# Will this change to a Trainium2 kernel pass its check?

The kernel runs 3 model parts in a row (tinystar, lstm, stablelm) on the 8 cores of one Trainium2 chip. It is written with Tile and Bass and kept as a source tree under src/, which a build step joins into one file. The check builds it, runs it in the instruction-level simulator with the race detector on, and compares the outputs with a reference. The source before the change passes.

## The change

~~~diff
--- a/src/common/norm.py
+++ b/src/common/norm.py
@@ -1,17 +1,25 @@
 from contextlib import nullcontext
 from src.common import moves
-from src.common.types import Act, Alu
+from src.common.types import BF16, Act, Alu
+STATS = 6
+def features(t):
+    n = 2 * (t.shape[-1] - STATS)
+    wide = t.bitcast(BF16)
+    return wide[:, 0:n] if len(t.shape) == 2 else wide[:, :, 0:n]
+def beside(t):
+    n = t.shape[-1] - STATS
+    return t[:, n:] if len(t.shape) == 2 else t[:, :, n:]
 def stats(s, chunks, p, eps):
     for i, x in enumerate(chunks):
         s.dve.mark(s.lanes.nc.vector.bn_stats(p.st[:, i, :], x))
-    finish_stats(s, p, eps)
-def finish_stats(s, p, eps):
+    finish_stats(s, p, eps, p.st)
+def finish_stats(s, p, eps, t, view=None):
     nc = s.lanes.nc
     s.dve.wait_self()
-    s.dve.mark(nc.vector.bn_aggr(p.mv[:], p.st[:]))
+    s.dve.mark(nc.vector.bn_aggr(p.mv[:], t[:] if view is None else view))
     s.dve.wait_self()
     s.dve.mark(nc.vector.tensor_scalar(p.rstd[:], p.mv[:, 1:2], eps, None, Alu.add))
-    s.hand(s.dve, p.rstd, p.st, p.mv)
+    s.hand(s.dve, p.rstd, t, p.mv)
 def power(lanes, c, p, send=None):
     with lanes.tc.issue_after(send.ins) if send is not None else nullcontext():
         lanes.nc.gpsimd.tensor_tensor(p.rstd[:], p.rstd[:], c.minus_half[:], Alu.pow)
--- a/src/duet.py
+++ b/src/duet.py
@@ -35,13 +35,16 @@
             for n in steps:
                 project.rows(s, self.arena, self.c, self.ls, n, 7, s.act)
         return piece
+    def rows_beside(self, s):
+        project.rows(s, self.arena, self.c, self.ls, 1, 7, s.dve)
     def first_rows(self, n):
         def piece(s):
-            project.rows(s, self.arena, self.c, self.ls, n, 7, s.dve)
+            if n == 0:
+                project.rows(s, self.arena, self.c, self.ls, n, 7, s.dve)
             project.first_rows(s, self.arena, self.ls, n, 6)
         return piece
-    def statistics(self, s):
-        heads.statistics(s, self.sl)
+    def turned(self, s):
+        heads.turned(s, self.arena, self.c, self.sl)
     def own_columns(self, s):
         load.own_input(s, self.c, self.sl, self.own)
     def qkv(self, part):
@@ -74,19 +77,19 @@
             (self.second_drive, self.pump(3), self.drive(1, low), self.turn(6)),
             (self.drive(1, high), self.own_inputs, self.columns, self.pump(2), self.first_rows(0), self.drive(2, low), self.turn(2), self.decode.prepare),
             (self.first_rows(1), self.pump(2, behind=True), self.drive(2, high), self.turn(4)),
-            (self.statistics, self.drive(3, low + high)),
-            (self.own_columns, self.pump(2), self.qkv(0), self.qkv(1), self.rotate),
-            (self.pump(4), self.queries, self.own_rows(2, 3), self.scores(0), self.rows(0)),
-            (self.pump(4), self.own_rows(4, 5), self.scores(1), self.scores(2), self.rows(1), self.weigh(0), self.weigh(1), self.rows(2), self.spread(0), self.spread(1)),
-            (self.scores(3), self.rows(3), self.weigh(2), self.weigh(3), self.qkv(2), self.mixed(0), self.mixed(1), self.spread(2),
-             self.taken(0), self.finished(0), self.spread(3), self.own_rows(6), self.mixed(2), self.mixed(3)),
+            (self.turned, self.qkv(0), self.qkv(1), self.rotate),
+            (self.own_columns, self.pump(4), self.queries, self.drive(3, low + high), self.scores(0), self.rows(0), self.own_rows(2)),
+            (self.pump(4), self.scores(1), self.scores(2), self.rows(1), self.weigh(0), self.weigh(1), self.rows(2), self.spread(0), self.spread(1),
+             self.own_rows(3)),
+            (self.pump(2), self.scores(3), self.rows(3), self.weigh(2), self.weigh(3), self.mixed(0), self.spread(2), self.spread(3), self.own_rows(4)),
+            (self.qkv(2), self.mixed(1), self.taken(0), self.finished(0), self.own_rows(5, 6), self.mixed(2), self.mixed(3)),
         )
     def sends(self):
         ls, sl, out = self.ls, self.sl, self.outputs
-        first = lambda cores, *rows: [lambda: self.exchange.to_first(*(out.rows(ls, i) for i in rows), kept=[out.tokens(ls, *cores)])]
-        steps = [first((0, 1)), first((2, 3)), [lambda: self.exchange.gather(sl.x[:], ls.first[:])], first((4,)), first((5,), 0), first((6,)),
-                 first((7,), 1) + [lambda: out.store_rows(0)]]
-        return steps + [[out.store_tokens, lambda: out.store_rows(1)]]
+        first = lambda n, *rows: [lambda: self.exchange.to_first(*(out.rows(ls, i) for i in rows), kept=[out.tokens(ls, n)])]
+        store = lambda *ns: [lambda: out.store_tokens(*ns)]
+        return (first(0), first(1), [lambda: self.exchange.gather(sl.x[:], ls.first[:])], first(2) + store(0, 1), first(3), first(4, 0) + store(2, 3),
+                first(5) + [lambda: out.store_rows(0)], store(4, 5))
     def run(self, outputs):
         self.outputs = outputs
         lanes, arena, c, ls, sl = self.lanes, self.arena, self.c, self.ls, self.sl
@@ -97,11 +100,13 @@
             load.small(s, self.ins, sl, self.vectors)
             self.keys.turn(s, 6)
         for n, (pieces, sends) in enumerate(zip(self.pieces(), self.sends())):
-            steps.run(lanes, arena, c, ls, n, self.exchange, pieces, sends)
-            if n == 3:
+            steps.run(lanes, arena, c, ls, n, self.exchange, pieces, sends, self.rows_beside if n == 2 else None)
+            if n == 2:
+                with Section(lanes, "statistics") as s:
+                    heads.statistics(s, sl)
                 norm.power(lanes, c, sl, self.exchange.cc.last_trigger)
                 with Section(lanes, "centre") as s:
-                    heads.turned(s, arena, c, sl)
+                    heads.centre(s, sl)
         with Section(lanes, "mix") as s:
             self.taken(1)(s)
             self.finished(1)(s)
@@ -110,11 +115,11 @@
             self.exchange.gather(sl.mixall[half][:].rearrange("p r u b -> p r (u b)"), sl.mixt[half][:].rearrange("p u b -> p (u b)"))
         output.run(lanes, arena, sl, 0)
         output.run(lanes, arena, sl, 1)
-        rows = [outputs.rows(ls, i) for i in (2, 3)]
+        rows = [outputs.rows(ls, i) for i in (1, 2, 3)]
         last = [(sl.y2all[half][part], sl.y2[half][part], lambda r, half=half, part=part: sl.y2all[half][part, r, :], range(8))
                 for half, part in enumerate((slice(0, 64), slice(64, 128)))]
-        self.exchange.to_first(rows[0], last[0], rows[1], last[1], settle=ls.y0[:])
-        for i in (2, 3):
+        self.exchange.to_first(*rows, *last, settle=ls.y0[:])
+        for i in (1, 2, 3):
             outputs.store_rows(i)
         for half in range(2):
             outputs.store_last(sl.y2all[half], half)
--- a/src/lstm/plan.py
+++ b/src/lstm/plan.py
@@ -1,4 +1,5 @@
 from src.common.types import BF16, F32, P
+from src.common.norm import STATS
 from src.lstm.config import AHEAD, FT, HID, KT, PER, SEQS, STEPS
 class Plan:
     def inputs(self, n, k):
@@ -31,5 +32,5 @@
         self.h0 = [keys.take(f"ls_h0{i}", [SEQS, HID // 2], BF16) for i in range(2)]
         late = arena.region("ring", skip=62 * 1024)
         self.c0 = late.take("ls_c0", [SEQS, P], BF16)
-        self.first = late.take("ls_first", [P, P], BF16)
+        self.first = late.take("ls_first", [P, P // 2 + STATS], F32)
 
--- a/src/lstm/project.py
+++ b/src/lstm/project.py
@@ -1,5 +1,6 @@
 import concourse.bass as bass
 from src.common import moves
+from src.common.norm import beside, features
 from src.common.types import P
 from src.lstm.config import AHEAD, FT, KT, PER, SEQS
 FIRST = (slice(0, SEQS), slice(SEQS, P))
@@ -31,7 +32,10 @@
     ps = arena.bank(bank)[part, 0:P]
     s.claim(s.pe, bank, ("rows", n))
     n = s.pe.mark(nc.tensor.matmul(ps, lhsT=p.natural[:, 0:part.stop - part.start], rhs=p.y1[0][:, n, :], start=True, stop=True))
-    s.give(bank, s.dve, moves.copy_after(s, s.dve, p.first[part, :], ps, (s.pe, n)))
+    out = p.first[part, :]
+    s.give(bank, s.dve, moves.copy_after(s, s.dve, features(out), ps, (s.pe, n)))
+    s.dve.wait_self()
+    s.dve.mark(nc.vector.bn_stats(beside(out), features(out)))
     s.hand(s.pe, p.y1[0])
     s.done(s.pe, p.natural, arena.pairs[bank // 2])
     s.hand(s.dve, p.first)
--- a/src/lstm/steps.py
+++ b/src/lstm/steps.py
@@ -1,29 +1,31 @@
 from src.common.order import Section
 from src.common.warm import warm
 from src.lstm import cell
-def run(lanes, arena, c, p, n, exchange, pieces, after):
+from src.lstm.config import OUT
+def run(lanes, arena, c, p, n, exchange, pieces, after, beside=None):
     i, t = divmod(n, 2)
     with Section(lanes, f"step{n}") as s:
         s.early(s.pe, arena.pairs[i % 2])
         s.early(s.act, p.gate, p.prod, arena.pairs[i % 2])
         s.early(s.dve, p.gate, p.prod, *p.cell, p.send[t])
+        state = p.state[n - 1] if n else p.h0t
         if n == 0:
             for q in cell.ORDER:
-                cell.back(s, arena, p, 0, 0, q, p.h0t)
+                cell.back(s, arena, p, 0, 0, q, state)
             warm(s, arena, 4, c.ident[:], p.w_back[:, 0, :], 8)
             s.done(s.pe, c.ident)
-            def add(q):
+        def add(q):
+            if q == OUT and beside:
+                beside(s)
+            if n == 0:
                 cell.drive(s, arena, c, p, 0, (q,), (0,))
                 return s.pe.n
-            state = p.h0t
-        else:
-            state = p.state[n - 1]
-            add = lambda q: s.pe.mark(cell.back(s, arena, p, i, t, q, state))
+            return s.pe.mark(cell.back(s, arena, p, i, t, q, state))
         cell.advance(s, arena, p, i, t, add)
         s.give(p.w_back.name, s.pe)
-        s.done(s.pe, p.w_back, arena.pairs[i % 2])
-        s.done(s.pe, state)
+        s.done(s.pe, p.w_back, state, arena.pairs[i % 2])
         s.sp.wait(s.dve, s.dve.n)
+        lanes.nc.sync.nop()
         for piece in pieces:
             piece(s)
     exchange.gather(p.state[n][:], p.send[t][:])
--- a/src/outputs.py
+++ b/src/outputs.py
@@ -1,20 +1,24 @@
 from src.common.types import BF16, P
 from src.lstm.config import SEQS, STEPS
 from src.tinystar.config import D
+TOKENS = ((0, 1), (2, 3), (4,), (5,), (6,), (7,))
 class Outputs:
     def __init__(self, nc, outs, pid):
         self.nc, self.outs, self.pid = nc, outs, pid
-        self.y0 = nc.dram_tensor("y0all", [P, 8, D], BF16)
+        self.y0 = {cores: nc.dram_tensor(f"y0all{cores[0]}", [P, len(cores), D], BF16) for cores in TOKENS}
         self.y1 = [nc.dram_tensor(f"y1all{i}", [SEQS, 2, 8 * P], BF16) for i in range(STEPS // 2)]
     def buffers(self):
-        return [self.y0[:, :, :], *(t[:, :, :] for t in self.y1)]
-    def tokens(self, ls, *cores):
-        return self.y0[:, cores[0]:cores[-1] + 1, :], ls.y0[:], lambda r: self.y0[:, r, :], cores
+        return [t[:, :, :] for t in (*self.y0.values(), *self.y1)]
+    def tokens(self, ls, n):
+        cores = TOKENS[n]
+        return self.y0[cores][:, :, :], ls.y0[:], lambda r: self.y0[cores][:, r - cores[0], :], cores
     def rows(self, ls, i):
         return self.y1[i][:, :, :], ls.y1[i][:], lambda r: self.y1[i][:, :, r * P:(r + 1) * P], range(8)
-    def store_tokens(self):
-        self.nc.sync.dma_start(out=self.outs[0].rearrange("(i c) d -> i c d", c=8), in_=self.y0[:, :, :], max_dma_last_dim=512,
-                               cond=self.pid < 1)
+    def store_tokens(self, *ns):
+        for n in ns:
+            cores = TOKENS[n]
+            rows = self.outs[0].rearrange("(i c) d -> i c d", c=8)[:, cores[0]:cores[-1] + 1, :]
+            self.nc.sync.dma_start(out=rows, in_=self.y0[cores][:, :, :], max_dma_last_dim=512, cond=self.pid < 1)
     def store_rows(self, i):
         for t in range(2):
             first = (2 * i + t) * SEQS
--- a/src/schedule.py
+++ b/src/schedule.py
@@ -33,7 +33,7 @@
         for load in loads:
             load.over(slots[slot])
     return [*first, *second[:3], w_back, w_in, h0a, h0b, b_in, w_own, *second[3:], c0, *values[:2], *keys[:12], *w_q, *keys[12:15], *w_v, *w_k,
-            keys[15], *values[2:12], *w_o, *values[12:]]
+            keys[15], *values[2:8], *values[10:12], *w_o, *values[8:10], *values[12:]]
 def run(tc, ins, outs):
     nc = tc.nc
     arena, lanes = Arena(nc), Lanes(tc, DMAS)
--- a/src/stablelm/attend.py
+++ b/src/stablelm/attend.py
@@ -18,7 +18,7 @@
         s.done(s.dve, self.p.qx, *self.p.px)
     def scores(self, s, g):
         nc, p, bank = self.nc, self.p, SCORES[g]
-        s.claim(s.pe, bank)
+        s.claim(s.pe, bank, ("gates", bank // 2))
         ps = self.arena.bank(bank)[:, 0:P].rearrange("p (h b) -> p h b", b=PER)
         for keys in p.keys[PARTS * g:PARTS * (g + 1)]:
             s.claim(s.pe, ("turned", keys.name))
--- a/src/stablelm/heads.py
+++ b/src/stablelm/heads.py
@@ -4,17 +4,17 @@
 TURNED = (range(0, 5), range(5, 8))
 def twice(h):
     return (*TURNED[h], *(8 + k for k in TURNED[h]))
-def halves(p):
-    x = p.x[:].rearrange("b r n -> b (r n)")
-    return [x[:, h * 512:(h + 1) * 512] for h in range(2)]
 def statistics(s, p):
-    norm.stats(s, halves(p), p, EPS)
-    s.hand(s.dve, p.x)
+    norm.finish_stats(s, p, EPS, p.x, norm.beside(p.x[:]))
+def centre(s, p):
+    out, x = p.xn[:].rearrange("p (r n) -> p r n", n=P), norm.features(p.x[:])
+    for h in range(2):
+        norm.centre(s, out[:, 4 * h:4 * h + 4], x[:, 4 * h:4 * h + 4], p)
+    s.done(s.dve, p.mv, p.rstd, p.xn, p.x)
 def turned(s, arena, c, p):
-    ready = [norm.centre(s, p.xn[:, h * 512:(h + 1) * 512], x, p) for h, x in enumerate(halves(p))]
-    s.done(s.dve, p.mv, p.rstd, p.xn, p.x)
     for h, lane in enumerate((s.dve, s.act)):
-        n = norm.turn(s, c, 6 + h, arena.bank16(6 + h), [p.xn[:, k * P:(k + 1) * P] for k in TURNED[h]], max(ready))
+        s.claim(s.pe, 6 + h)
+        n = moves.turn(s, c, arena.bank16(6 + h), [p.xn[:, k * P:(k + 1) * P] for k in TURNED[h]])
         lane.wait(s.pe, n)
         scaled(s, lane, arena, p, h)
     s.done(s.pe, p.xn, c.ident, arena.pairs[3])
--- a/src/stablelm/load.py
+++ b/src/stablelm/load.py
@@ -1,4 +1,5 @@
 import concourse.bass as bass
+from src.common import norm
 from src.common.stream import Load, split
 from src.common.types import P, Alu
 from src.stablelm.config import CHUNK, E, GROUPS, KT, OWN, PER
@@ -38,6 +39,6 @@
     halves = (slice(0, KT // 2), slice(KT // 2, KT))
     return [[Load(t, *split(t[:, ks], view(name, ks), 4)) for ks in halves] for t, name in zip((*p.w, p.w_o), "qkvo")]
 def own_input(s, c, p, lane):
-    src = p.x[:].rearrange("b (q r) n -> b q (r n)", r=2)[:, bass.ds(c.pid % 4, 1), :]
-    s.load(lane, p.xown[:], src.rearrange("b q n -> b (q n)"), p.xown, p.x)
+    src = norm.features(p.x[:]).rearrange("b (q r) n -> b q r n", r=2)[:, bass.ds(c.pid % 4, 1)]
+    s.load(lane, p.xown[:].rearrange("b (r n) -> b r n", r=2), src.rearrange("b q r n -> b (q r) n"), p.xown, p.x)
 
--- a/src/stablelm/plan.py
+++ b/src/stablelm/plan.py
@@ -1,4 +1,5 @@
 from src.common.types import BF16, F32, P
+from src.common.norm import STATS
 from src.stablelm.config import BATCH, CHUNK, GROUPS, HALF, HEADS, KT, OWN, PER, ROT, RUN
 KB = 1024
 VALUES = (("ring", 45 * KB), ("ring", 18 * KB), ("ring", 27 * KB), ("ring", 36 * KB), ("raw", 0), ("ring", 0), ("keys", 0), ("keys", 8 * KB))
@@ -22,9 +23,8 @@
         places = [(name, skip + at) for name, skip in VALUES for at in (0, 4 * KB)]
         self.values = [arena.region(name, skip=skip).take(f"sl_v{i}", [P, CHUNK, RUN], BF16) for i, (name, skip) in enumerate(places)]
         early = arena.region("act")
-        self.x = early.take("sl_x", [P, 8, P], BF16)
+        self.x = early.take("sl_x", [P, 8, P // 2 + STATS], F32)
         self.xown = early.take("sl_xown", [P, OWN], BF16)
-        self.st = early.take("sl_st", [P, 2, 6], F32)
         self.mv = early.take("sl_mv", [P, 2], F32)
         self.rstd = early.take("sl_rstd", [P, 1], F32)
         self.stat = early.take("sl_stat", [P, 8, GROUPS], F32)
--- a/src/tinystar/ffn.py
+++ b/src/tinystar/ffn.py
@@ -43,7 +43,7 @@
     awake(4)
     s.pe.wait(s.dve, s.dve.n)
     awake(2)
-    norm.finish_stats(s, p, EPS)
+    norm.finish_stats(s, p, EPS, p.st)
     s.pe.wait(s.dve, s.dve.n)
     awake(2)
 def up(s, arena, p, l, weights, side, counts):
~~~

## Review

The change moves statistics, centring, pumps and row projections between steps, and alters tiles x and first. How do claim, give, hand, done, early and wait in src/common/order.py order accesses?

~~~text
$ cat -n src/common/order.py | sed -n '1,76p'
1	class Lane:
2	    def __init__(self, engine, sem):
3	        self.engine, self.sem, self.n, self.seen = engine, sem, 0, {}
4	    def mark(self, inst, by=1):
5	        inst.then_inc(self.sem, by)
6	        self.n += by
7	        return self.n
8	    def wait(self, other, n):
9	        if n > self.seen.get(other, 0):
10	            self.engine.wait_ge(other.sem, n)
11	            self.seen[other] = n
12	    def wait_self(self):
13	        self.wait(self, self.n)
14	class Lanes:
15	    def __init__(self, tc, dmas):
16	        nc = tc.nc
17	        self.tc, self.nc = tc, nc
18	        self.spare = [tc.alloc_semaphore(f"dma{i}") for i in range(dmas)]
19	        self.pe = Lane(nc.tensor, tc.alloc_semaphore("lane_pe"))
20	        self.act = Lane(nc.scalar, tc.alloc_semaphore("lane_act"))
21	        self.dve = Lane(nc.vector, tc.alloc_semaphore("lane_dve"))
22	        self.pool = Lane(nc.gpsimd, tc.alloc_semaphore("lane_pool"))
23	        self.sp = Lane(nc.sync, None)
24	        self.dmas = []
25	    def dma(self):
26	        lane = Lane(None, self.spare.pop(0))
27	        self.dmas.append(lane)
28	        return lane
29	class Section:
30	    def __init__(self, lanes, name):
31	        self.lanes, self.name, self.keys, self.credits, self.arrivals = lanes, name, {}, {}, {}
32	        self.ends, self.hands, self.banks = {}, [], {}
33	        self.pe, self.act, self.dve, self.pool, self.sp = lanes.pe, lanes.act, lanes.dve, lanes.pool, lanes.sp
34	    def _all(self):
35	        return [self.pe, self.act, self.dve, self.pool, self.sp, *self.lanes.dmas]
36	    def __enter__(self):
37	        for lane in self._all():
38	            lane.n, lane.seen = 0, {}
39	        self.guard = self.lanes.tc.tile_critical(name=self.name, done=self.keys)
40	        self.guard.__enter__()
41	        return self
42	    def done(self, lane, *tensors):
43	        self.banks.update({(lane, t.name): (lane.n, t) for t in tensors if t.name.startswith("banks")})
44	        self.ends.setdefault(lane, {}).update((t.name, t) for t in tensors if not t.name.startswith("banks"))
45	    def hand(self, lane, *tensors, skip=0):
46	        self.hands.append((lane, lane.n + skip, tensors))
47	    def alone(self, c, lane, *tensors):
48	        self.hand(lane, *tensors)
49	        lane.mark(lane.engine.copy(c.spark[:], c.minus_half[:]) if lane is self.act else lane.engine.engine_nop())
50	    def early(self, lane, *tensors):
51	        lane.engine.clobber_nop([lane.engine.lower_ap(t[:]) for t in tensors])
52	    def give(self, what, lane, n=None):
53	        self.credits.setdefault(what, []).append((lane, lane.n if n is None else n))
54	    def claim(self, lane, *what):
55	        for one in what:
56	            for other, n in self.credits.pop(one, ()):
57	                lane.wait(other, n)
58	    def arrived(self, lane, tensor):
59	        for dma, n in self.arrivals.get(tensor.name, ()):
60	            lane.wait(dma, n)
61	    def load(self, lane, out, in_, *tensors, engine=None, run=None):
62	        cap = {"max_dma_last_dim": run} if run else {}
63	        n = lane.mark((engine or self.lanes.nc.sync).dma_start(out=out, in_=in_, **cap), 16)
64	        if tensors:
65	            self.done(lane, *tensors)
66	        return n
67	    def __exit__(self, *args):
68	        if args[0] is None:
69	            for (lane, _), (n, bank) in self.banks.items():
70	                self.keys.setdefault((lane.sem, n), []).append(bank[:])
71	            for lane, n, tensors in self.hands:
72	                self.keys.setdefault((lane.sem, min(n, lane.n)), []).extend(t[:] for t in tensors)
73	            for lane in self._all():
74	                if lane.n:
75	                    self.keys.setdefault((lane.sem, lane.n), []).extend(t[:] for t in self.ends.get(lane, {}).values())
76	        return self.guard.__exit__(*args)
~~~

src/common/order.py wipes seen counts per Section at lines 37 to 38. In src/stablelm/heads.py, what do statistics, turned, project and rotate claim and hand over?

~~~text
$ cat -n src/stablelm/heads.py | sed -n '1,80p'
1	from src.common import moves, norm
2	from src.common.types import P, Alu, Axis
3	from src.stablelm.config import BATCH, E, EPS, GROUPS, HEADS, KT, OWN, PER, ROT
4	TURNED = (range(0, 5), range(5, 8))
5	def twice(h):
6	    return (*TURNED[h], *(8 + k for k in TURNED[h]))
7	def halves(p):
8	    x = p.x[:].rearrange("b r n -> b (r n)")
9	    return [x[:, h * 512:(h + 1) * 512] for h in range(2)]
10	def statistics(s, p):
11	    norm.stats(s, halves(p), p, EPS)
12	    s.hand(s.dve, p.x)
13	def turned(s, arena, c, p):
14	    ready = [norm.centre(s, p.xn[:, h * 512:(h + 1) * 512], x, p) for h, x in enumerate(halves(p))]
15	    s.done(s.dve, p.mv, p.rstd, p.xn, p.x)
16	    for h, lane in enumerate((s.dve, s.act)):
17	        n = norm.turn(s, c, 6 + h, arena.bank16(6 + h), [p.xn[:, k * P:(k + 1) * P] for k in TURNED[h]], max(ready))
18	        lane.wait(s.pe, n)
19	        scaled(s, lane, arena, p, h)
20	    s.done(s.pe, p.xn, c.ident, arena.pairs[3])
21	def scaled(s, lane, arena, p, h):
22	    ps = arena.bank16(6 + h)
23	    for k in twice(h):
24	        i = k % 8 - TURNED[h][0]
25	        norm.scale(s, lane, p.ht[:, k, :], ps[:, i * P:(i + 1) * P], p.vec[:, k:k + 1], p.vec[:, KT + k:KT + k + 1])
26	    s.give(6 + h, lane)
27	    s.give(("ht", h), lane)
28	    s.done(lane, p.ht, p.vec, arena.pairs[3])
29	def project(s, arena, c, p, n):
30	    nc = s.lanes.nc
31	    bank, cols = 6 + n % 2, slice(n * OWN, (n + 1) * OWN)
32	    s.claim(s.pe, bank)
33	    ps = arena.bank(bank)[:, 0:OWN]
34	    for h in range(2):
35	        s.claim(s.pe, ("ht", h))
36	        for k in twice(h):
37	            nc.tensor.matmul(ps, lhsT=p.ht[:, k, :], rhs=p.w[n][:, k, :], start=k == 0, stop=False)
38	    k = s.pe.mark(nc.tensor.matmul(ps, lhsT=c.ones[:, 0:P], rhs=p.bias[:, cols], start=False, stop=True))
39	    s.give(p.w[n].name, s.pe, k)
40	    lane = s.dve if n % 2 else s.act
41	    s.give(bank, lane, moves.copy_after(s, lane, p.qkv[:, cols], ps, (s.pe, k)))
42	    s.give("qkv", lane)
43	    s.hand(s.pe, p.ht)
44	    s.done(s.pe, p.w[n], p.bias, c.ones, arena.pairs[3])
45	    s.done(lane, p.qkv, arena.pairs[3])
46	def rotate(s, p):
47	    nc = s.lanes.nc
48	    x = p.qkv[:, 0:2 * OWN].rearrange("p (h t r) -> p h t r", h=2 * HEADS, r=ROT)[:, :, 0:2, :]
49	    a, b = (p.rot[:, i, :].rearrange("p (h t r) -> p h t r", t=2, r=ROT) for i in range(2))
50	    s.claim(s.dve, "qkv")
51	    s.dve.wait_self()
52	    s.dve.mark(nc.vector.tensor_tensor(a, x, p.cs[:, 0:2, :].unsqueeze(1).to_broadcast([P, 2 * HEADS, 2, ROT]), Alu.mult))
53	    for t in range(2):
54	        one = p.cs[:, 2 + t:3 + t, :].to_broadcast([P, 2 * HEADS, ROT])
55	        s.dve.mark(nc.vector.tensor_tensor(b[:, :, t, :], x[:, :, 1 - t, :], one, Alu.mult))
56	    s.dve.wait_self()
57	    n = s.dve.mark(nc.vector.tensor_tensor(x, a, b, Alu.add))
58	    s.dve.wait_self()
59	    q, k = p.qkv[:, 0:OWN], p.qkv[:, OWN:2 * OWN]
60	    s.dve.mark(nc.vector.tensor_tensor(k, q, k, Alu.mult))
61	    s.dve.wait_self()
62	    s.dve.mark(nc.vector.tensor_reduce(p.stat[:, 7, :], k.rearrange("p (h e) -> p h e", e=E), axis=Axis.X, op=Alu.add))
63	    moves.copy_after(s, s.act, p.qd[:], q, (s.dve, n))
64	    s.done(s.dve, p.qkv, p.rot, p.cs, p.stat)
65	    s.done(s.act, p.qkv, p.qd)
66	def regroup(s, p, ps, values, out, picks, rows=slice(0, P)):
67	    nc, n = s.lanes.nc, rows.stop - rows.start
68	    spread = p.conv[:, picks, 0:n].rearrange("p (c j) -> p c j", j=PER)
69	    cols = n // PER
70	    first = rows.start // PER
71	    wide = values[:, first:first + cols].unsqueeze(2).to_broadcast([P, cols, PER])
72	    k = s.dve.mark(nc.vector.tensor_tensor(spread, wide, p.place[:].unsqueeze(1).to_broadcast([P, cols, PER]), Alu.mult))
73	    s.pe.wait(s.dve, k)
74	    k = s.pe.mark(nc.tensor.matmul(ps[rows, 0:GROUPS], lhsT=p.conv[:, picks, 0:n], rhs=p.quarter[:], start=True, stop=True))
75	    k = moves.copy_after(s, s.dve, out[rows], ps[rows, 0:GROUPS], (s.pe, k))
76	    s.done(s.pe, p.conv, p.quarter)
77	    s.done(s.dve, p.conv, p.place, p.stat)
78	    return k
79	def spread(s, arena, c, p, decode):
80	    ps = arena.bank16(6)[:, 0:2 * P]
~~~

Which bytes do the tiles x, xown, mv, rstd and values take in src/stablelm/plan.py?

~~~text
$ cat -n src/stablelm/plan.py | sed -n '1,55p'
1	from src.common.types import BF16, F32, P
2	from src.stablelm.config import BATCH, CHUNK, GROUPS, HALF, HEADS, KT, OWN, PER, ROT, RUN
3	KB = 1024
4	VALUES = (("ring", 45 * KB), ("ring", 18 * KB), ("ring", 27 * KB), ("ring", 36 * KB), ("raw", 0), ("ring", 0), ("keys", 0), ("keys", 8 * KB))
5	class Plan:
6	    def __init__(self, arena):
7	        const = arena.region("const", skip=14 * KB + 512)
8	        self.rows = const.take("sl_rows", [2 * KT, P], BF16)
9	        self.vec = const.take("sl_vec", [P, 2 * KT], F32)
10	        self.bias = const.take("sl_bias", [P, 3 * OWN], BF16)
11	        self.cs16 = const.take("sl_cs16", [P, 4, ROT], BF16)
12	        self.cs = const.take("sl_cs", [P, 4, ROT], F32)
13	        self.stack = const.take("sl_stack", [P, OWN // HEADS], BF16)
14	        self.place = const.take("sl_place", [P, PER], F32)
15	        self.quarter = const.take("sl_quarter", [P, GROUPS], F32)
16	        self.w = [arena.region("ring", skip=skip * KB).take(f"sl_w{n}", [P, KT, OWN], BF16) for n, skip in (("q", 0), ("k", 9), ("v", 54))]
17	        self.w_o = arena.region("ring", skip=9 * KB).take("sl_w_o", [P, KT, OWN], BF16)
18	        keys = arena.region("keys")
19	        self.keys = [keys.take(f"sl_k{i}", [P, CHUNK, P, 2], BF16) for i in range(BATCH // CHUNK)]
20	        keys = arena.region("keys", skip=P)
21	        self.raw = [keys.take(f"sl_raw{i}", [P, CHUNK, RUN], BF16) for i in range(BATCH // CHUNK)]
22	        places = [(name, skip + at) for name, skip in VALUES for at in (0, 4 * KB)]
23	        self.values = [arena.region(name, skip=skip).take(f"sl_v{i}", [P, CHUNK, RUN], BF16) for i, (name, skip) in enumerate(places)]
24	        early = arena.region("act")
25	        self.x = early.take("sl_x", [P, 8, P], BF16)
26	        self.xown = early.take("sl_xown", [P, OWN], BF16)
27	        self.st = early.take("sl_st", [P, 2, 6], F32)
28	        self.mv = early.take("sl_mv", [P, 2], F32)
29	        self.rstd = early.take("sl_rstd", [P, 1], F32)
30	        self.stat = early.take("sl_stat", [P, 8, GROUPS], F32)
31	        self.ht = arena.region("act", skip=26112).take("sl_ht", [P, KT, P], BF16)
32	        early = arena.region("act", skip=26112 + 4 * KB)
33	        self.qkv = early.take("sl_qkv", [P, 3 * OWN], F32)
34	        self.rot = early.take("sl_rot", [P, 2, 8 * 2 * ROT], F32)
35	        self.qd = early.take("sl_qd", [P, OWN], BF16)
36	        self.qx = early.take("sl_qx", [P, 2, HEADS, BATCH], BF16)
37	        assert early.at <= arena.region("act", skip=36 * KB).at
38	        late = arena.region("act", skip=8 * KB)
39	        self.y2all = [late.take(f"sl_y2all{i}", [P, 8, OWN], BF16) for i in range(2)]
40	        self.xn = arena.region("act", skip=43904).take("sl_xn", [P, HALF], BF16)
41	        dead = arena.region("const", skip=2 * KB)
42	        self.scores = dead.take("sl_scores", [P, GROUPS, P], F32)
43	        self.back = dead.take("sl_back", [P, GROUPS, P], BF16)
44	        self.weights = dead.take("sl_weights", [P, GROUPS, P], BF16)
45	        self.px = [dead.take(f"sl_px{g}", [P, 2, 8, PER], BF16) for g in range(GROUPS)]
46	        self.conv = dead.take("sl_conv", [P, 2, P], F32)
47	        assert dead.at <= arena.region("const", skip=11 * KB).at
48	        late = arena.region("act", skip=16 * KB)
49	        self.m1 = late.take("sl_m1", [P, HEADS, P], BF16)
50	        self.mix32 = late.take("sl_mix32", [P, OWN], F32)
51	        self.mixb = late.take("sl_mixb", [P, OWN], BF16)
52	        self.mixt = [late.take(f"sl_mixt{i}", [P, 2, P // 2], BF16) for i in range(2)]
53	        self.y2 = [late.take(f"sl_y2{i}", [P, OWN], BF16) for i in range(2)]
54	        late = arena.region("act", skip=3 * KB)
55	        self.mixall = [late.take(f"sl_mixall{i}", [P, 8, 2, P // 2], BF16) for i in range(2)]
~~~

src/stablelm/plan.py line 25 starts sl_x in region act, with sl_mixall from 3 KB by line 54. Where does the order of streamed loads lie in src/schedule.py?

~~~text
$ cat -n src/schedule.py | sed -n '1,52p'
1	from src.common.arena import Arena
2	from src.common.consts import Consts
3	from src.common.exchange import Exchange
4	from src.common.order import Lanes
5	from src.common.stream import RING, Stream, split
6	from src.duet import Duet
7	from src.outputs import Outputs
8	from src.lstm import load as lstm_load
9	from src.lstm import start as lstm_start
10	from src.lstm.config import STEPS
11	from src.lstm.plan import Plan as LstmPlan
12	from src.stablelm import load as stablelm_load
13	from src.stablelm.keys import Keys
14	from src.stablelm.plan import Plan as StablelmPlan
15	from src.tinystar import layers as tinystar
16	from src.tinystar import load as tinystar_load
17	from src.tinystar.plan import Plan as TinystarPlan
18	SENDS = 2 + 2 * 2 + 2 + STEPS + 6 + 1 + STEPS // 2 + 2 + 2 + 1
19	DMAS = RING + 5
20	def all_loads(ins, c, ts, ls, sl):
21	    first, second = tinystar_load.loads(ins, ts, 0), tinystar_load.loads(ins, ts, 1)
22	    keys = stablelm_load.cache(sl.raw, ins["stablelm_k_past"], lambda out, src: split(out, src, 4))
23	    values = stablelm_load.cache(sl.values, ins["stablelm_v_past"], lambda out, src: split(out, src, 4))
24	    w_q, w_k, w_v, w_o = stablelm_load.weights(ins, sl)
25	    slots = ts.slots.tensors
26	    for i, load in enumerate(values[12:]):
27	        load.over(sl.keys[i])
28	    for i, slot in ((0, 5), (2, 2), (4, 3), (6, 4)):
29	        for load in values[i:i + 2]:
30	            load.over(slots[slot])
31	    w_back, w_in, h0a, h0b, c0, b_in, w_own = lstm_load.loads(ins, c, ls)
32	    for slot, loads in ((0, w_q), (1, w_k), (6, (c0, *w_v))):
33	        for load in loads:
34	            load.over(slots[slot])
35	    return [*first, *second[:3], w_back, w_in, h0a, h0b, b_in, w_own, *second[3:], c0, *values[:2], *keys[:12], *w_q, *keys[12:15], *w_v, *w_k,
36	            keys[15], *values[2:12], *w_o, *values[12:]]
37	def run(tc, ins, outs):
38	    nc = tc.nc
39	    arena, lanes = Arena(nc), Lanes(tc, DMAS)
40	    ts, ls, sl = TinystarPlan(arena), LstmPlan(arena), StablelmPlan(arena)
41	    stream = Stream(lanes)
42	    def first(s, c):
43	        tinystar_load.first(s, ins, c, ts, lanes.dma())
44	    c = Consts(lanes, arena, first, (*ts.rows, ls.b_in, sl.bias))
45	    outputs = Outputs(nc, outs, c.pid)
46	    stream.add(all_loads(ins, c, ts, ls, sl))
47	    keys, vectors = Keys(sl), [lanes.dma() for _ in range(2)]
48	    buffers = [*(t[:] for t in (*ts.kvall, *ts.htx, ts.partx, *ls.xt, *ls.state, sl.x, *sl.mixall, *sl.y2all)), *outputs.buffers()]
49	    with Exchange(tc, SENDS, buffers) as exchange:
50	        hand_over = lambda s, ready: lstm_start.turned(s, arena, c, ls, ready)
51	        tinystar.run(lanes, arena, c, ts, stream, exchange, ins, vectors, ls.y0, hand_over, keys)
52	        Duet(lanes, arena, c, ls, sl, keys, stream, exchange, ins, vectors[0]).run(outputs)
~~~

In src/lstm/cell.py, when is add called for the OUT quarter, and which waits stand around it?

~~~text
$ cat -n src/lstm/cell.py | sed -n '1,58p'
1	from src.common.types import P, Act, Alu
2	from src.lstm.config import CELL, FORGET, FT, IN, KT, OUT, SEQS
3	ORDER = (FORGET, IN, CELL, OUT)
4	def gate(arena, i, t, q):
5	    bank = t if q in (FORGET, CELL) else 1 - t
6	    return arena.bank(2 * (i % 2) + bank)[:, q * SEQS:(q + 1) * SEQS]
7	def fold(s, p):
8	    both = p.w_in[:, 0:2, :]
9	    s.dve.mark(s.lanes.nc.vector.tensor_tensor(both, both, p.w_in[:, FT:KT, :], Alu.add))
10	    s.hand(s.dve, p.w_in)
11	def drive(s, arena, c, p, i, quarters, steps=(0, 1)):
12	    nc = s.lanes.nc
13	    s.claim(s.pe, ("gates", i % 2))
14	    for q in quarters:
15	        for t in steps:
16	            out = gate(arena, i, t, q)
17	            for k in range(FT):
18	                nc.tensor.matmul(out, lhsT=p.w_in[:, k, q * P:(q + 1) * P], rhs=p.inputs(2 * i + t, k), start=i > 0 and q == IN and k == 0, stop=False,
19	                                 skip_group_check=True)
20	            last = nc.tensor.matmul(out, lhsT=p.b_in[:, q * P:(q + 1) * P], rhs=c.ones[:, 0:SEQS], start=False, stop=False, skip_group_check=True)
21	    s.pe.mark(last)
22	    s.done(s.pe, p.w_in, p.b_in, *(p.xt[min(2 * i + t, 1)] for t in steps), c.ones, arena.pairs[i % 2])
23	def back(s, arena, p, i, t, q, state):
24	    for k in range(KT):
25	        last = s.lanes.nc.tensor.matmul(gate(arena, i, t, q), lhsT=p.w_back[:, k, q * P:(q + 1) * P], rhs=state[:, k, :],
26	                                        start=i + t == 0 and q in (FORGET, IN) and k == 0, stop=k == KT - 1, skip_group_check=True)
27	    return last
28	def advance(s, arena, p, i, t, add):
29	    nc = s.lanes.nc
30	    old, new = p.cell[t], p.cell[1 - t]
31	    over = {CELL: FORGET, OUT: IN}
32	    read = {}
33	    for q in ORDER:
34	        if q in over:
35	            s.pe.wait(s.act, read[over[q]])
36	        s.act.wait(s.pe, add(q))
37	        read[q] = s.act.mark(nc.scalar.activation(p.gate[:, q, :], gate(arena, i, t, q), Act.Tanh, scale=1.0 if q == CELL else 0.5))
38	        if q == FORGET:
39	            s.dve.wait(s.act, read[q])
40	            s.dve.mark(nc.vector.scalar_tensor_tensor(p.prod[:, 1, :], p.gate[:, q, :], 1.0, old[:], Alu.add, Alu.mult))
41	        if q == CELL:
42	            s.dve.wait(s.act, read[q])
43	            s.dve.mark(nc.vector.scalar_tensor_tensor(p.prod[:, 0, :], p.gate[:, IN, :], 1.0, p.gate[:, q, :], Alu.add, Alu.mult))
44	            s.dve.wait_self()
45	            summed = s.dve.mark(nc.vector.tensor_tensor(p.prod[:, 1, :], p.prod[:, 0, :], p.prod[:, 1, :], Alu.add))
46	    s.give(("gates", i % 2), s.act)
47	    s.done(s.act, arena.pairs[i % 2])
48	    s.act.wait(s.dve, summed)
49	    n = s.act.mark(nc.scalar.activation(p.prod[:, 0, :], p.prod[:, 1, :], Act.Tanh, scale=0.5))
50	    s.dve.wait(s.act, read[OUT])
51	    s.dve.mark(nc.vector.tensor_scalar(p.gate[:, OUT, :], p.gate[:, OUT, :], 0.5, 0.5, Alu.mult, Alu.add))
52	    s.dve.wait_self()
53	    s.dve.mark(nc.vector.tensor_scalar(new[:], p.prod[:, 1, :], 0.5, None, Alu.mult))
54	    s.dve.wait(s.act, n)
55	    s.hand(s.act, p.gate, p.prod)
56	    s.dve.mark(nc.vector.tensor_tensor(p.send[t][:], p.gate[:, OUT, :], p.prod[:, 0, :], Alu.mult))
57	    s.hand(s.dve, p.send[t])
58	    s.hand(s.dve, p.gate, p.prod, *p.cell, skip=1)
~~~

Which bytes do state, y1, natural, h0t, c0 and first take in src/lstm/plan.py?

~~~text
$ cat -n src/lstm/plan.py | sed -n '1,34p'
1	from src.common.types import BF16, F32, P
2	from src.lstm.config import AHEAD, FT, HID, KT, PER, SEQS, STEPS
3	class Plan:
4	    def inputs(self, n, k):
5	        src = self.xt[0] if n == 0 else self.xt[1]
6	        return src[:].rearrange("p r (n f b) -> p n f r b", f=FT, b=PER)[:, max(n - 1, 0), k]
7	    def __init__(self, arena):
8	        early = arena.region("act", skip=3072)
9	        self.xt = [early.take(f"ls_xt{i}", [P, 8, n * FT * PER], BF16) for i, n in enumerate(AHEAD)]
10	        act = arena.region("act", skip=12 * 1024)
11	        self.state = [act.take(f"ls_state{i}", [P, KT, SEQS], BF16) for i in range(STEPS)]
12	        h0t = act.at
13	        self.h0t = act.take("ls_h0t", [P, KT, SEQS], BF16)
14	        self.xown = arena.place("ls_xown", [P, STEPS, SEQS], BF16, h0t)
15	        act = arena.region("act", skip=36 * 1024)
16	        self.send = [act.take(f"ls_send{i}", [P, SEQS], BF16) for i in range(2)]
17	        self.cell = [act.take(f"ls_cell{i}", [P, SEQS], F32) for i in range(2)]
18	        self.gate = act.take("ls_gate", [P, 4, SEQS], F32)
19	        self.prod = act.take("ls_prod", [P, 2, SEQS], F32)
20	        self.xsend = act.take("ls_xsend", [P, STEPS, FT, PER], BF16)
21	        self.y1 = [act.take(f"ls_y1{i}", [SEQS, 2, P], BF16) for i in range(4)]
22	        self.y0 = arena.region("act", skip=46080).take("y0", [P, FT * P], BF16)
23	        const = arena.region("const", skip=11 * 1024)
24	        self.w_own = const.take("ls_w_own", [P, KT, P], BF16)
25	        self.b_in = const.take("ls_b_in", [P, 5 * P], BF16)
26	        self.natural = const.take("ls_natural", [SEQS, SEQS], BF16)
27	        raw = arena.region("raw")
28	        self.w_in = raw.take("ls_w_in", [P, KT, 4 * P], BF16)
29	        self.w_back = raw.take("ls_w_back", [P, KT, 4 * P], BF16)
30	        keys = arena.region("keys", skip=60 * 1024 + P)
31	        self.h0 = [keys.take(f"ls_h0{i}", [SEQS, HID // 2], BF16) for i in range(2)]
32	        late = arena.region("ring", skip=62 * 1024)
33	        self.c0 = late.take("ls_c0", [SEQS, P], BF16)
34	        self.first = late.take("ls_first", [P, P], BF16)
~~~

What do scores, rows, weigh and spread claim in src/stablelm/attend.py?

~~~text
$ cat -n src/stablelm/attend.py | sed -n '1,78p'
1	from src.common import moves
2	from src.common.types import P, Act, Alu, Axis
3	from src.stablelm.config import CHUNK, E, HEADS, OWN, PARTS, PER, SCALE
4	from src.stablelm.heads import regroup
5	SCORES = MIX = (4, 5, 0, 1)
6	class Decode:
7	    def __init__(self, nc, arena, c, p):
8	        self.nc, self.arena, self.c, self.p = nc, arena, c, p
9	        self.counts = {}
10	    def note(self, s, lane, *key):
11	        self.counts.setdefault((s, *key), []).append((lane, lane.n))
12	    def follow(self, s, lane, *key):
13	        for other, n in self.counts.get((s, *key), ()):
14	            lane.wait(other, n)
15	    def prepare(self, s):
16	        for t in (self.p.qx, *self.p.px):
17	            s.dve.mark(self.nc.vector.memset(t[:], 0.0))
18	        s.done(s.dve, self.p.qx, *self.p.px)
19	    def scores(self, s, g):
20	        nc, p, bank = self.nc, self.p, SCORES[g]
21	        s.claim(s.pe, bank)
22	        ps = self.arena.bank(bank)[:, 0:P].rearrange("p (h b) -> p h b", b=PER)
23	        for keys in p.keys[PARTS * g:PARTS * (g + 1)]:
24	            s.claim(s.pe, ("turned", keys.name))
25	        self.follow(s, s.pe, "queries")
26	        for b in range(g * PER, (g + 1) * PER):
27	            keys = p.keys[b // CHUNK]
28	            for t in range(2):
29	                last = nc.tensor.matmul(ps[:, :, b % PER], lhsT=keys[:, b % CHUNK, :, t], rhs=p.qx[:, t, :, b], start=b % PER + t == 0,
30	                                        stop=b % PER + t == PER, skip_group_check=True)
31	        s.pe.mark(last)
32	        self.note(s, s.pe, "scored", g)
33	        for keys in p.keys[PARTS * g:PARTS * (g + 1)]:
34	            s.give(keys.name, s.pe)
35	        s.done(s.pe, p.qx, self.arena.pairs[bank // 2], *p.keys[PARTS * g:PARTS * (g + 1)])
36	    def turned_scores(self, g):
37	        return self.arena.bank(SCORES[g])[:, P:2 * P]
38	    def rows(self, s, *groups):
39	        p, counts = self.p, []
40	        for g in groups:
41	            self.follow(s, s.act, "scored", g)
42	            counts.append(moves.copy(s, s.act, p.scores[:, g, :], self.arena.bank(SCORES[g])[:, 0:P]))
43	            s.done(s.act, p.scores, self.arena.pairs[SCORES[g] // 2])
44	        for g, n in zip(groups, counts):
45	            s.pe.wait(s.act, n)
46	            s.pe.mark(self.nc.tensor.transpose(self.turned_scores(g), p.scores[:, g, :], self.c.ident32[:]))
47	            self.note(s, s.pe, "rows", g)
48	            s.done(s.pe, p.scores, self.arena.pairs[SCORES[g] // 2], self.c.ident32)
49	    def weigh(self, s, g):
50	        nc, p, pair = self.nc, self.p, self.arena.pairs[SCORES[g] // 2]
51	        col = lambda i: p.stat[:, i, g:g + 1]
52	        self.follow(s, s.dve, "rows", g)
53	        s.dve.mark(nc.vector.reduce_max(col(1), self.turned_scores(g), axis=Axis.X))
54	        s.dve.wait_self()
55	        n = s.dve.mark(nc.vector.tensor_scalar(col(1), col(1), col(0), -SCALE, Alu.max, Alu.mult))
56	        s.act.wait(s.dve, n)
57	        s.act.mark(nc.scalar.activation(p.weights[:, g, :], self.turned_scores(g), Act.Exp, bias=col(1), scale=SCALE, accum_out=col(3)))
58	        s.act.mark(nc.scalar.activation(col(2), col(0), Act.Exp, bias=col(1), scale=SCALE))
59	        s.give(SCORES[g], s.act)
60	        self.note(s, s.act, "weighed", g)
61	        s.done(s.dve, p.stat, pair)
62	        s.done(s.act, p.stat, p.weights, pair)
63	    def spread(self, s, g):
64	        nc, p = self.nc, self.p
65	        col = lambda i: p.stat[:, i, g:g + 1]
66	        self.follow(s, s.dve, "weighed", g)
67	        s.dve.mark(nc.vector.tensor_tensor(col(4), col(3), col(2), Alu.add))
68	        s.dve.wait_self()
69	        s.dve.mark(nc.vector.reciprocal(col(4), col(4)))
70	        s.dve.wait_self()
71	        s.dve.mark(nc.vector.tensor_scalar(p.weights[:, g, :], p.weights[:, g, :], col(4), None, Alu.mult))
72	        s.dve.mark(nc.vector.tensor_tensor(col(5), col(2), col(4), Alu.mult))
73	        s.dve.wait_self()
74	        s.dve.mark(nc.vector.transpose(p.back[:, g, :], p.weights[:, g, :]))
75	        s.dve.wait_self()
76	        src = p.back[:, g, :].rearrange("p (r s b) -> p r s b", r=2, s=2)
77	        out = p.px[g][:].rearrange("p r (h s) b -> p h r s b", s=2)
78	        s.act.wait(s.dve, s.dve.n)
~~~

What do lines 79 to 143 of src/stablelm/attend.py wait for and give?

~~~text
$ cat -n src/stablelm/attend.py | sed -n '79,143p'
79	        for h in range(HEADS):
80	            rows = slice(h * PER, (h + 1) * PER)
81	            moves.copy(s, s.dve if h < 2 else s.act, out[rows, h], src[rows])
82	        for lane in (s.act, s.dve):
83	            self.note(s, lane, "spread", g)
84	            s.done(lane, p.stat, p.weights, p.back, p.px[g])
85	    def mix(self, s, g):
86	        nc, p, bank = self.nc, self.p, MIX[g]
87	        s.claim(s.pe, bank)
88	        self.follow(s, s.pe, "spread", g)
89	        ps = self.arena.bank(bank)[:, 0:8 * PER]
90	        for b in range(g * PER, (g + 1) * PER):
91	            values, at = p.values[b // CHUNK], b % PER * 8
92	            s.arrived(s.pe, values)
93	            for pair in range(2):
94	                last = nc.tensor.matmul(ps[:, at:at + 8], lhsT=values[:, b % CHUNK, pair * P:(pair + 1) * P], rhs=p.px[g][:, pair, :, b % PER],
95	                                        start=at == 0 and pair == 0, stop=b % PER == PER - 1 and pair == 1, skip_group_check=True)
96	        s.pe.mark(last)
97	        self.note(s, s.pe, "mixed", g)
98	        s.done(s.pe, p.px[g], self.arena.pairs[bank // 2], *p.values[PARTS * g:PARTS * (g + 1)])
99	    def take(self, s, g):
100	        p, pair = self.p, self.arena.pairs[MIX[g] // 2]
101	        src = self.arena.bank(MIX[g])[:, 0:8 * PER].rearrange("p (b h s) -> p s h b", h=HEADS, s=2)
102	        for t, lane in enumerate((s.act, s.dve)):
103	            rows = slice(t * E, (t + 1) * E)
104	            self.follow(s, lane, "mixed", g)
105	            moves.copy(s, lane, p.m1[rows, :, g * PER:(g + 1) * PER], src[rows, t])
106	            self.note(s, lane, "taken", g)
107	            s.give(MIX[g], lane)
108	            s.done(lane, p.m1, pair)
109	    def new_weights(self, s, half):
110	        rows = slice(half * 64, half * 64 + 64)
111	        for g in (2 * half, 2 * half + 1):
112	            self.follow(s, s.dve, "spread", g)
113	        s.dve.wait_self()
114	        s.claim(s.pe, 6)
115	        s.give(6, s.dve, regroup(s, self.p, self.arena.bank(6), self.p.stat[:, 5, :], self.p.stat[:, 6, :], half, rows))
116	    def finish(self, s, half):
117	        nc, p = self.nc, self.p
118	        rows = slice(half * 64, half * 64 + 64)
119	        for g in (2 * half, 2 * half + 1):
120	            self.follow(s, s.pe, "taken", g)
121	        s.claim(s.pe, 2 + half)
122	        ps = self.arena.bank(2 + half)[rows, 0:OWN]
123	        for h in range(HEADS):
124	            last = nc.tensor.matmul(ps[:, h * E:(h + 1) * E], lhsT=p.m1[:, h, rows], rhs=p.stack[:], start=h == 0, stop=h == 3, skip_group_check=True)
125	        n = s.pe.mark(last)
126	        s.done(s.pe, self.arena.pairs[1])
127	        heads = lambda t: t.rearrange("p (h e) -> p h e", e=E)
128	        new = heads(p.qkv[rows, 2 * OWN:])
129	        s.claim(s.dve, "qkv")
130	        s.dve.wait_self()
131	        s.dve.mark(nc.vector.tensor_tensor(heads(p.mix32[rows, :]), new, p.stat[rows, 6, :].unsqueeze(2).to_broadcast([64, HEADS, E]), Alu.mult))
132	        s.dve.wait_self()
133	        s.dve.wait(s.pe, n)
134	        n = s.dve.mark(nc.vector.tensor_tensor(p.mixb[rows, :], p.mix32[rows, :], ps, Alu.add))
135	        s.done(s.dve, self.arena.pairs[1])
136	        s.claim(s.pe, 7)
137	        s.pe.wait(s.dve, n)
138	        out = self.arena.bank16(7)[:, 0:P]
139	        n = moves.turn(s, self.c, out, [p.mixb[rows, u * P:(u + 1) * P] for u in range(2)], rows)
140	        s.give(7, s.dve, moves.copy_after(s, s.dve, p.mixt[half][:].rearrange("p u b -> p (u b)"), out, (s.pe, n)))
141	        s.done(s.pe, p.m1, p.stack, p.mixb, self.c.ident, self.arena.pairs[3])
142	        s.alone(self.c, s.dve, p.mixt[half])
143	        s.done(s.dve, p.mix32, p.mixb, p.stat, p.qkv, self.arena.pairs[3])
~~~

src/lstm/plan.py line 11 stacks the state tiles from 12 KB and src/stablelm/plan.py lines 48 to 53 place m1 to y2 from 16 KB, so own_rows(5) after finished(0) may read bytes of mix32. Which sizes do the config files give?

~~~text
$ grep -rnE '^[A-Z].*=' src
src/main.py:2:EIGHT = ("core_a", "core_b", "hbm")
src/tinystar/config.py:1:LAYERS = 2
src/tinystar/config.py:2:TOKENS, D, HEADS, E, FFN = 1024, 768, 12, 64, 3072
src/tinystar/config.py:3:KT = D // 128
src/tinystar/config.py:4:UT = FFN // 2 // 128
src/tinystar/config.py:5:BLOCKS = UT // KT
src/tinystar/config.py:6:EPS = 1e-5
src/tinystar/config.py:7:SCALE = 0.125
src/tinystar/config.py:8:NEG = -1e30
src/tinystar/config.py:9:JT = 8
src/tinystar/config.py:10:PARTS = (slice(0, 512), slice(512, D))
src/tinystar/config.py:11:GROUPS, PER = 3, 4
src/tinystar/config.py:12:ROWS = 32
src/tinystar/config.py:13:G_A, B_A, G_M, B_M, B_UP, B_Q, B_KV = 0, 6, 12, 18, 24, 36, 48
src/tinystar/config.py:14:VECTORS = 49
src/tinystar/project.py:7:Q_BANKS = (4, 5, 1, 2, 3, 6)
src/tinystar/ffn.py:7:UP_BANKS = (4, 5, 0, 1, 4, 5)
src/tinystar/attend.py:6:FIRST = {3: 0, 2: 6, 1: 2, 0: 2}
src/tinystar/attend.py:7:LATER = {3: 0, 1: 2, 2: 0, 0: 2}
src/tinystar/attend.py:8:UNITS = ((6, 7), (4, 5), (3,), (2,), (1,), (0,))
src/schedule.py:18:SENDS = 2 + 2 * 2 + 2 + STEPS + 6 + 1 + STEPS // 2 + 2 + 2 + 1
src/schedule.py:19:DMAS = RING + 5
src/common/arena.py:2:KB = 1024
src/common/arena.py:3:SIZES = {F32: 4, BF16: 2, U8: 1}
src/common/arena.py:4:REGIONS = {
src/common/arena.py:11:END = 160 * KB + 47616 + 128
src/common/stream.py:1:RING = 10
src/common/stream.py:2:RUN, LONG = 512, 1536
src/common/exchange.py:4:NODE = 128
src/common/types.py:2:F32, BF16, U8 = mybir.dt.float32, mybir.dt.bfloat16, mybir.dt.uint8
src/common/types.py:3:Alu, Act, Axis = mybir.AluOpType, mybir.ActivationFunctionType, mybir.AxisListType
src/common/types.py:4:CORES = 8
src/common/types.py:5:P = 128
src/common/types.py:6:GROUPS = [list(range(CORES))]
src/lstm/config.py:1:STEPS, SEQS, HID = 8, 96, 1024
src/lstm/config.py:2:KT = HID // 128
src/lstm/config.py:3:FT = 6
src/lstm/config.py:4:FIRST_I, PER = 32, 12
src/lstm/config.py:5:IN, FORGET, CELL, OUT = range(4)
src/lstm/config.py:6:AHEAD = (1, STEPS - 1)
(63 lines in all)
~~~

src/lstm/config.py line 1 gives SEQS 96 and line 2 makes KT 8, so each state tile takes 8 times 96 times 2, or 1536 bytes. The list was cut before src/stablelm/config.py; what are HEADS, OWN, PER and CHUNK there?

~~~text
$ cat -n src/stablelm/config.py | sed -n '1,11p'
1	BATCH, D, HEADS, E, PAST = 128, 2048, 4, 64, 128
2	HALF = D // 2
3	KT = D // 128
4	OWN = HEADS * E
5	RUN = 4 * E
6	GROUPS, PER = 4, 32
7	CHUNK = 8
8	PARTS = PER // CHUNK
9	ROT = 8
10	EPS = 1e-6
11	SCALE = 0.125
~~~

HEADS 4, OWN 256 put m1 at 16 to 17 KB and mix32, mixb and mixt at 17 to 19 KB, over states 2 to 4, while states 5 and 6 lie from 19.5 to 22.5 KB. take(0) now follows a mix of an earlier Section; what do the docs pages say of critical blocks, their done keys and semaphores?

~~~text
$ grep -rnE critical docs
(library or docs, not printed)
~~~

The docs grep pointed to programming-models/02-tile.md from line 118. What does a section with done keys wait for, per engine and per instruction?

~~~text
$ cat -n docs/trainium-docs/programming-models/02-tile.md | sed -n '116,180p'
(library or docs, not printed)
~~~

02-tile.md lines 151 to 157 say a body instruction waits for earlier Sections' listed work on each tensor it accesses; bn_aggr limits do not appear there. The 280-byte rows stay open, as do views in bitcast and bn_aggr. Lines read close the placement, bank and credit hazards. Does the changed kernel pass?

## Verdict

1. The change sends bn_stats beside the features, centres after step 2 and moves projections, drives, loads and stores.
2. Bytes: sl_x grows from 2048 to 2240 bytes; xown, mv, rstd and stat end below mixall at 3072.
3. State tiles take 1536 bytes from 12 KB. take(0) and finish(0) write 16 to 19 KB, states 2 to 4, projected by step 6; states 5 and 6, read afterwards in step 7, start at 19.5 KB.
4. Banks: drive(3) fills pair 1 in step 4, after step 3's gates, which done covers. scores(2) meets step 5's gates in bank 0 and now claims ("gates", 0). mixed(0) reaches take(0) through pair 2; the documented cross-Section wait orders it.
5. Counts: scaled gives banks 6, 7 and both ht keys, which project claims in the same Section for qkv(0) and qkv(1).
6. Loads: values 10 and 11 and w_o follow step 3's projections; values 8 and 9 follow drive(3); values 12 to 15 follow scores(0).
7. Sends: token groups still total six; stores trace after their sends.
8. The heaviest risk, Section-crossing reuse, is closed by the done lists and the documented rule. Open: limits on strided bn_aggr, bitcast and 280-byte sends; likely harmless.

Forecast: passes.

## The check

~~~text
tile_stack_tinystar_lstm_stablelm.py: 35 modules, 1737 lines
Relative error of output 0 in the simulator: 4.566e-03
Relative error of output 1 in the simulator: 4.888e-03
Relative error of output 2 in the simulator: 5.971e-03
1 passed
~~~

## What the pass rests on

The printed result answers the question: the changed kernel passes, with relative errors 4.566e-03, 4.888e-03 and 5.971e-03. The new bn_stats in src/lstm/project.py reads features that a DVE copy wrote just before. Does the check fail once the wait between them is gone?

In first_rows the DVE copy writes the 128 features of ls_first from PSUM, and the new bn_stats on the same engine reads them at once. Tile orders a Section's instructions behind earlier work on their tensors, but it puts no waits between the instructions of one body, so s.dve.wait_self() alone orders this read after the write. Without it bn_stats should start while the copy may still be in flight, and the race detector should report a data race on the feature bytes of ls_first.

~~~diff
--- a/src/lstm/project.py
+++ b/src/lstm/project.py
@@ -34,7 +34,6 @@
     n = s.pe.mark(nc.tensor.matmul(ps, lhsT=p.natural[:, 0:part.stop - part.start], rhs=p.y1[0][:, n, :], start=True, stop=True))
     out = p.first[part, :]
     s.give(bank, s.dve, moves.copy_after(s, s.dve, features(out), ps, (s.pe, n)))
-    s.dve.wait_self()
     s.dve.mark(nc.vector.bn_stats(beside(out), features(out)))
     s.hand(s.pe, p.y1[0])
     s.done(s.pe, p.natural, arena.pairs[bank // 2])
~~~

The build likely succeeds, and the race detector likely stops the run with a RaceCondition on ls_first between the DVE copy and bn_stats in step 1.

~~~text
tile_stack_tinystar_lstm_stablelm.py: 35 modules, 1736 lines
E   concourse.bass_interp.WorkerRaceCondition: Worker process crashed during simulation: 1 (exit code 1), 2 (exit code 1), 3 (exit code 1), 4 (exit code 1), 5 (exit code 1), 6 (exit code 1), 7 (exit code 1), 8 (exit code 1)
E   Worker 1 raised bass_rust.RaceCondition: Single-core race (core 0)
E   READ(timed_kernel/ls_first_176) without proper synchronization with prior op WRITE(timed_kernel/ls_first_176) which is DVE instruction #190, but this READ is only synchronized with DVE instructions through #189.
E   Prior Instruction I-3180 : DVE TensorCopy wait:S[lane_pe]>=220 out=[dt.bfloat16@timed_kernel/ls_first_176_set:[[140, 96], [1, 128]]] in=[dt.float32@banks67_set:[[1024, 96], [1, 128]]]  update:S[lane_dve]++1 layer=timed_kernel
E   Current Instruction I-3181 : DVE BNStats out=[dt.float32@timed_kernel/ls_first_176_set+64:[[70, 96], [1, 6]]] in=[dt.bfloat16@timed_kernel/ls_first_176_set:[[140, 96], [1, 128]]]  update:S[lane_dve]++1 layer=timed_kernel
E   Prior WRITE AP: PhysicalAccessPattern(ap=[[140, 96], [1, 128]], offset=0, dtype=dt.bfloat16, dynamic_ap_info=None, memref='timed_kernel/ls_first_176', memsetref='timed_kernel/ls_first_176_set', shape_register=None, bass_ap=None)
E   Current READ AP: PhysicalAccessPattern(ap=[[140, 96], [1, 128]], offset=0, dtype=dt.bfloat16, dynamic_ap_info=None, memref='timed_kernel/ls_first_176', memsetref='timed_kernel/ls_first_176_set', shape_register=None, bass_ap=None)
E   Shadow view of prior WRITE:1188
E   Shadow view of current READ:1188
E   Prior Instruction Traceback:
E     File "test_sim_stack_tinystar_lstm_stablelm.py", line 1161, in test_tile_stack_tinystar_lstm_stablelm
E       _rtest()
E     File "test_sim_stack_tinystar_lstm_stablelm.py", line 867, in test_tile_stack_tinystar_lstm_stablelm
E       _ret = tile_stack_tinystar_lstm_stablelm_kernel(tc, ins, outs)
E     File "src/main.py:10, in tile_stack_tinystar_lstm_stablelm_kernel
E       schedule__run(tc, ins, outs)
E     File "src/schedule.py:52, in schedule__run
E       duet__Duet(lanes, arena, c, ls, sl, keys, stream, exchange, ins, vectors[0]).run(outputs)
E     File "src/duet.py:103, in run
E       lstm_steps__run(lanes, arena, c, ls, n, self.exchange, pieces, sends, self.rows_beside if n == 2 else None)
E     File "src/lstm/steps.py:30, in lstm_steps__run
E       piece(s)
E     File "src/duet.py:44, in piece
E       lstm_project__first_rows(s, self.arena, self.ls, n, 6)
E     File "src/lstm/project.py:36, in lstm_project__first_rows
E       s.give(bank, s.dve, common_moves__copy_after(s, s.dve, common_norm__features(out), ps, (s.pe, n)))
E     File "src/common/moves.py:15, in common_moves__copy_after
E       return common_moves__copy(s, lane, out, in_)
E     File "src/common/moves.py:11, in common_moves__copy
E       return lane.mark((nc.scalar.copy if lane is s.act else nc.vector.tensor_copy)(out, in_))
E   Current Instruction Traceback:
E     File "test_sim_stack_tinystar_lstm_stablelm.py", line 1161, in test_tile_stack_tinystar_lstm_stablelm
E       _rtest()
E     File "test_sim_stack_tinystar_lstm_stablelm.py", line 867, in test_tile_stack_tinystar_lstm_stablelm
E       _ret = tile_stack_tinystar_lstm_stablelm_kernel(tc, ins, outs)
E     File "src/main.py:10, in tile_stack_tinystar_lstm_stablelm_kernel
E       schedule__run(tc, ins, outs)
E     File "src/schedule.py:52, in schedule__run
E       duet__Duet(lanes, arena, c, ls, sl, keys, stream, exchange, ins, vectors[0]).run(outputs)
E     File "src/duet.py:103, in run
...
E     File "src/lstm/project.py:37, in lstm_project__first_rows
E       s.dve.mark(nc.vector.bn_stats(common_norm__beside(out), common_norm__features(out)))
E   caused by RuntimeError: in instruction I-3181: OpDebugInfo(OpDebugInfoData { op_name: None, tensorizer_id: None, filename: Some("tile_stack_tinystar_lstm_stablelm.py"), lineno: Some(420), bass_funcname: Some("lstm_project__first_rows"), kernel_name: Some("test_tile_stack_tinystar_lstm_stablelm:timed_kernel"), 
E   (The other workers' errors are in this exception's `raised`, and on stderr.)
1 failed
~~~

## Why

The changed kernel passed. In first_rows of src/lstm/project.py a DVE TensorCopy writes the features of ls_first from PSUM, and the new bn_stats on DVE reads them; s.dve.wait_self() between them waits for lane_dve to reach the copy's count. With that wait removed, worker 1 raised RaceCondition: the BNStats read was synchronized with DVE instructions only through #189, while the copy was #190. The runs isolate this wait alone, not the larger sl_x, the moved drive(3), the reordered loads or the ("gates", 0) claim. In these runs the copy and bn_stats on one engine inside a Section raced without a wait on the copy's count and passed with it; finish_stats, before and after the change, likewise has wait_self between bn_aggr and the tensor_scalar that reads p.mv.

Read before the verdict: src/common/order.py:1-76, src/stablelm/heads.py:1-80, src/stablelm/plan.py:1-55, src/schedule.py:1-52, src/lstm/cell.py:1-58, src/lstm/plan.py:1-34, src/stablelm/attend.py:1-78, src/stablelm/attend.py:79-143, src/stablelm/config.py:1-11, docs/trainium-docs/programming-models/02-tile.md:116-180.
